# Will this change to a Trainium2 kernel pass its check?

The kernel runs 3 model parts in a row (whispe, codegen350, persimmon) on the 8 cores of one Trainium2 chip. It is written with Tile and Bass and kept as a source tree under src/, which a build step joins into one file. The check builds it, runs it in the instruction-level simulator with the race detector on, and compares the outputs with a reference. The source before the change passes.

## The change

~~~diff
--- a/src/codegen350/mlp.py
+++ b/src/codegen350/mlp.py
@@ -1,5 +1,5 @@
 from src.common.arena import Banks
-from src.common.env import ACT, BF16, P, RANKS
+from src.common.env import ACT, BF16, F32, P, RANKS
 from src.common.mlp import Partial, hidden, total
 from src.codegen350 import config as C
 def _cols(b):
@@ -21,12 +21,11 @@
         x.scatter(x.inbox.parts[self.b][:], self.part[:].rearrange("p s f -> p (s f)"))
 def finish(env, st, y0, b, bank):
     own = slice(b * C.BLOCK, (b + 1) * C.BLOCK)
-    ps, sums = env.arena.norm_bank(bank, "c_sum")
-    total(env, ps, env.exchange.inbox.parts[b][:].rearrange("p r (k i) -> p r k i", i=C.BLOCK), env.consts.ident, [y0[:, :, own]])
+    ps = env.arena.bank(bank, [P, C.KT, C.BLOCK], F32, "c_sum")
+    total(env, ps[:], env.exchange.inbox.parts[b][:].rearrange("p r (k i) -> p r k i", i=C.BLOCK), env.consts.ident, [y0[:, :, own]])
     for ct in range(C.KT):
         env.bias.onto_features("c.b_down", ps[:, ct, :], ct, True)
-    env.nc.vector.tensor_copy(st.y1[:, :, own], ps)
-    return sums
+    env.nc.vector.tensor_copy(st.y1[:, :, own], ps[:])
 def rows_out(env, st, bank):
     nc, y1 = env.nc, env.exchange.inbox.y1
     ps = env.arena.bank(bank, [C.OWN, C.DIM], BF16, "c_rows")
--- a/src/codegen350/norm_in.py
+++ b/src/codegen350/norm_in.py
@@ -1,7 +1,12 @@
+from src.common.env import F32, P
 from src.common.norms import norm_columns
 from src.codegen350 import config as C
-def norm_in(env, st, pool, y0, b, sums):
-    x = y0[:, :, b * C.BLOCK : (b + 1) * C.BLOCK]
-    yield from norm_columns(env, pool, sums, st.h_own[:, b, :, :], x, x, C.EPS)
-    env.exchange.gather(env.exchange.inbox.h[b][:].rearrange("p r k i -> p r (k i)"), st.h_own[:, b, :, :].rearrange("p k i -> p (k i)"))
+def norm_in(env, st, pool, y0, bank):
+    x = y0[:, :, : C.OWN]
+    sums = env.arena.bank(bank, [P, 2, C.OWN], F32, "c_ln")
+    def sent(first):
+        b, box = first // C.BLOCK, env.exchange.inbox
+        env.exchange.gather(box.h[b][:].rearrange("p r k i -> p r (k i)"), st.h_own[:, b, :, :].rearrange("p k i -> p (k i)"))
+    outs = {b * C.BLOCK: st.h_own[:, b, :, :] for b in (1, 0)}
+    yield from norm_columns(env, pool, sums, outs, x, x, C.EPS, sent)
 
--- a/src/common/arena.py
+++ b/src/common/arena.py
@@ -14,13 +14,13 @@
 _W3 = _row(_end(_W2), ("p.w_up", 32768), ("p.w_down", 32768))
 _HID = _row(0, *[(f"w.hid{b}", 2048) for b in BLOCKS])
 _P_ACT = _row(_W1["w.w_o"][0], ("p.hid", 4096), ("p.xn_own", 512), ("p.twice", 1024))
-_IN = _row(_end(_W3), *[(f"in.mix{b}", 512) for b in BLOCKS], *[(f"in.h{b}", 4096) for b in BLOCKS], *[(f"in.parts{b}", 4096) for b in BLOCKS], ("in.cols", 1024))
+_IN = _row(_end(_W3), ("in.mix0", 1024), ("in.mix1", 512), *[(f"in.h{b}", 4096) for b in BLOCKS], *[(f"in.parts{b}", 4096) for b in BLOCKS], ("in.cols", 1024))
 _FRONT = _row(_end(_IN), *[(f"w.x{t}", 2048) for t in range(6)], ("w.q", 1536), ("w.k", 1536), ("w.v", 1536), ("w.h", 12288))
 _SOFT = _row(_end(_IN), *[(f"w.p{i}", 1536) for i in BLOCKS], *[(f"w.pt{i}", 1536) for i in BLOCKS])
 _C_ACT = _row(_end(_IN), ("c.h_own", 1024), ("c.q", 1024), ("c.k", 1024), ("c.v", 1024), ("c.mix", 1024), ("c.hid", 4096),
               *[(f"c.p{i}", 1024) for i in range(2)], *[(f"c.pt{i}", 1024) for i in range(2)], ("c.y1", 1024))
 _PART = _row(_FRONT["w.h"][0], ("part0", 4096), ("part1", 4096), ("w.rows", 2048), ("c.rows", 2048))
-_BACK = _row(_end(_FRONT), *[(f"w.mix{b}", 512) for b in BLOCKS], ("w.x1", 3072), *[(f"w.h2_own{b}", 512) for b in BLOCKS], ("w.y0", 1536), ("w.own", 2048))
+_BACK = _row(_end(_FRONT), ("w.mix0", 1024), ("w.mix1", 512), ("w.x1", 3072), *[(f"w.h2_own{b}", 512) for b in BLOCKS], ("w.y0", 1536), ("w.own", 2048))
 _P_BACK = _row(_end(_FRONT), ("p.x_flat", 1024), ("p.y2", 1024), ("p.pos0", 1024), ("p.pos1", 1024))
 PLAN = {**_W1, **_W2, **_W3, **_HID, **_P_ACT, **_IN, **_FRONT, **_SOFT, **_C_ACT, **_PART, **_BACK, **_P_BACK}
 class Arena:
@@ -36,9 +36,6 @@
         return self.sbuf.tile(list(shape), dtype, name=name.replace(".", "_"), offset=at)
     def bank(self, first, shape, dtype, name):
         return self.psum.tile(list(shape), dtype, name=name, tag=f"bank{first}_{name}", offset=first * BANK)
-    def norm_bank(self, first, name):
-        both = self.bank(first, [128, 320], FLOAT32, name)
-        return both[:, :256].rearrange("p (k i) -> p k i", k=8), both[:, 256:].rearrange("p (j i) -> p j i", j=2)
 class Banks:
     def __init__(self, arena, firsts, name):
         self.arena, self.firsts, self.name, self.n = arena, firsts, name, 0
--- a/src/common/exchange.py
+++ b/src/common/exchange.py
@@ -5,7 +5,7 @@
 class Inbox:
     def __init__(self, env):
         a, nc = env.arena, env.nc
-        self.mix = [a.place(f"in.mix{b}", [P, RANKS, 32], BF16) for b in range(3)]
+        self.mix = [a.place(f"in.mix{g}", [P, RANKS, n], BF16) for g, n in enumerate((64, 32))]
         self.h = [a.place(f"in.h{b}", [P, RANKS, 8, 32], BF16) for b in range(3)]
         self.parts = [a.place(f"in.parts{b}", [P, RANKS, 256], BF16) for b in range(3)]
         self.cols = a.place("in.cols", [P, RANKS, 2, 32], BF16)
--- a/src/common/mlp.py
+++ b/src/common/mlp.py
@@ -34,8 +34,8 @@
             nc.scalar.copy(dst, src)
         else:
             nc.vector.tensor_copy(dst, src)
-def total(env, ps, parts, ident, more=()):
+def total(env, ps, parts, ident, more=(), start=True):
     terms = [parts[:, r, :] for r in range(8)] + list(more)
     for n, term in enumerate(terms):
-        env.nc.tensor.matmul(ps, ident[:], term, start=n == 0, stop=False, skip_group_check=True)
+        env.nc.tensor.matmul(ps, ident[:], term, start=start and n == 0, stop=False, skip_group_check=True)
 
--- a/src/common/norms.py
+++ b/src/common/norms.py
@@ -14,7 +14,7 @@
         env.nc.scalar.activation(out, turned, ACT.Identity, bias=bias, scale=gain)
     else:
         env.nc.vector.tensor_scalar(out, turned, gain, bias, op0=ALU.mult, op1=ALU.add)
-def norm_columns(env, pool, sums, out, x, x_bf16, eps):
+def norm_columns(env, pool, sums, outs, x, x_bf16, eps, sent):
     nc = env.nc
     _, tiles, n = x.shape
     dim = tiles * P
@@ -22,13 +22,17 @@
     for t in range(tiles):
         nc.tensor.matmul(sums[:, 0, :], env.consts.ones[:], x_bf16[:, t, :], start=t == 0, stop=t == tiles - 1)
     yield
-    c = pool.tile(wide, F32, name="lc_c")
+    c = pool.tile(wide, F32, name="lc_c", bufs=1)
     nc.vector.scalar_tensor_tensor(c[:], sums[:, 0, :].unsqueeze(1).broadcast_to(wide), -1.0 / dim, x, op0=ALU.mult, op1=ALU.add)
-    sq = pool.tile(wide, BF16, name="lc_sq")
+    sq = pool.tile(wide, BF16, name="lc_sq", bufs=1)
     nc.scalar.activation(sq[:], c[:], ACT.Square)
     for t in range(tiles):
         nc.tensor.matmul(sums[:, 1, :], env.consts.ones[:], sq[:, t, :], start=t == 0, stop=t == tiles - 1)
     yield
     h = rsqrt(env, pool, sums[:, 1, :], 1.0 / dim, eps)
-    nc.vector.scalar_tensor_tensor(out, c[:], -2.0, h[:].unsqueeze(1).broadcast_to(wide), op0=ALU.mult, op1=ALU.mult)
+    for first, out in outs.items():
+        part = slice(first, first + out.shape[2])
+        scale = h[:, part].unsqueeze(1).broadcast_to(list(out.shape))
+        nc.vector.scalar_tensor_tensor(out, c[:, :, part], -2.0, scale, op0=ALU.mult, op1=ALU.mult)
+        sent(first)
 
--- a/src/common/rsqrt.py
+++ b/src/common/rsqrt.py
@@ -4,8 +4,8 @@
 def rsqrt(env, pool, total, scale, eps):
     nc = env.nc
     shape = list(total.shape)
-    v, g, h, t = (pool.tile(shape, F32, name=f"rs_{n}") for n in "vght")
-    bits = pool.tile(shape, U32, name="rs_bits")
+    v, g, h, t = (pool.tile(shape, F32, name=f"rs_{n}", bufs=1) for n in "vght")
+    bits = pool.tile(shape, U32, name="rs_bits", bufs=1)
     nc.vector.tensor_scalar(v[:], total, scale, eps, op0=ALU.mult, op1=ALU.add)
     nc.vector.tensor_single_scalar(bits[:], v[:].bitcast(U32), 1, op=ALU.logical_shift_right)
     nc.vector.tensor_scalar(bits[:], bits[:], -1.0, float(MAGIC), op0=ALU.mult, op1=ALU.add)
--- a/src/persimmon/norm_in.py
+++ b/src/persimmon/norm_in.py
@@ -1,6 +1,8 @@
+from src.common.env import F32, P
 from src.common.norms import norm_columns
 from src.persimmon import config as C
-def norm_in(env, st, pool, y1, sums):
-    yield from norm_columns(env, pool, sums, st.xn_own[:], y1, y1, C.EPS)
-    env.exchange.gather(env.exchange.inbox.h[2][:].rearrange("p r k i -> p r (k i)"), st.xn_own[:].rearrange("p k i -> p (k i)"))
+def norm_in(env, st, pool, y1, bank):
+    sums = env.arena.bank(bank, [P, 2, C.BLOCK], F32, "p_ln")
+    send = lambda _: env.exchange.gather(env.exchange.inbox.h[2][:].rearrange("p r k i -> p r (k i)"), st.xn_own[:].rearrange("p k i -> p (k i)"))
+    yield from norm_columns(env, pool, sums, {0: st.xn_own[:]}, y1, y1, C.EPS, send)
 
--- a/src/schedule.py
+++ b/src/schedule.py
@@ -65,7 +65,7 @@
     warm(env, 3)
     norm.affine(2)
     project.turned("k", 2)
-    att = w_attention.attention(env, w, pool, (1, 0, 2))
+    att = w_attention.attention(env, w, pool, (2, 3, 0, 1, 4, 5))
     play(att)
     project.values(2)
     project.turned("q", 2)
@@ -73,49 +73,52 @@
 def whispe_attention(env, const, pool, w, att):
     fold = w_setup.fold(env, w, const)
     play((att, 2), fold)
-    for _ in range(5):
+    for _ in range(8):
         play(att, fold)
-    merge = w_merge.merge(env, w, pool, 1)
-    play(att, fold, merge, att, merge, att, merge, (att, 2))
     merge = w_merge.merge(env, w, pool, 0)
-    play(fold, merge, att, merge, att, merge)
+    play(merge, (att, 2), merge, att, merge, att, merge)
     drain(att, fold)
 def whispe_mlp(env, const, pool, w, c, p):
-    weave(chain(w_mlp.up(env, w, 1), w_mlp.down(env, w, 1, part(env, 0))), w_merge.merge(env, w, pool, 2), first=1)
+    warm = env.consts.warm
+    merge = w_merge.merge(env, w, pool, 1)
+    play(merge)
     c_setup.turn(env, c, const, pool)
+    warm(env, 4, 0)
+    fold = c_setup.fold(env, c, const)
+    weave(chain(w_mlp.up(env, w, 1), w_mlp.up(env, w, 0)), merge, every=2)
+    weave(w_mlp.down(env, w, 1, part(env, 0)), fold)
+    weave(w_mlp.down(env, w, 0, part(env, 1)), fold)
     c_setup.place(env, c)
-    fold = c_setup.fold(env, c, const)
-    play(fold)
-    weave(w_mlp.up(env, w, 0), chain(fold))
-    norm = codegen_norm(env, pool, w, c, 1, 6)
-    play((norm, 2))
-    weave(w_mlp.down(env, w, 0, part(env, 1)), norm)
+    finish = w_mlp.Finish(env, w, 0, 6)
+    up = w_mlp.up(env, w, 2)
+    play(up, up)
+    finish.take(1, True)
     p_setup.turn(env, p, const)
-    weave(w_mlp.up(env, w, 2), fold)
+    play(up, up)
+    finish.take(0, False)
+    finish.write()
+    norm = c_norm.norm_in(env, c, pool, w.y0, 7)
+    weave(w_mlp.down(env, w, 2, part(env, 0)), norm)
     drain(fold)
-def codegen_norm(env, pool, w, c, b, bank):
-    sums = w_mlp.finish(env, w, b, bank)
-    yield
-    yield from c_norm.norm_in(env, c, pool, w.y0, b, sums)
 def codegen(env, const, pool, w, c, p):
     project = c_qkv.Project(env, c, pool)
     fold = p_setup.fold(env, p, const)
-    norm = codegen_norm(env, pool, w, c, 0, 7)
-    play((norm, 2))
-    weave(chain(project.run(1), project.queries(1)), norm)
+    drain(project.run(1), project.queries(1))
     weave(c_mlp.up(env, c, 1), fold)
     drain(project.run(0))
     down = [c_mlp.Down(env, c, b, part(env, b)) for b in (0, 1)]
     weave(c_attention.attention(env, c, pool, 1), down[1].mlp())
     drain(down[1].attention())
-    weave(w_mlp.down(env, w, 2, part(env, 0)), fold)
-    sums = c_mlp.finish(env, c, w.y0, 1, 7)
+    drain(fold)
+    last = w_mlp.Finish(env, w, 1, 6)
+    last.take(2, True)
+    last.write()
+    c_mlp.finish(env, c, w.y0, 1, 7)
     p_setup.place(env, p)
     y1 = c.y1[:, :, 32:64]
-    weave(p_norm.norm_in(env, p, pool, y1, sums), project.queries(0))
+    weave(p_norm.norm_in(env, p, pool, y1, 6), project.queries(0))
     p_finish.send_residual(env, p, y1)
-    drain(fold, c_mlp.up(env, c, 0))
-    w_mlp.finish(env, w, 2, 6)
+    drain(c_mlp.up(env, c, 0))
     att = c_attention.attention(env, c, pool, 0)
     play((att, 2))
     weave(p_mlp.up(env, p), att)
--- a/src/whispe/attention.py
+++ b/src/whispe/attention.py
@@ -2,25 +2,26 @@
 from src.common.env import ALU, F32, P
 from src.common.softmax import Pipeline, Unit
 from src.whispe import config as C
-def attention(env, st, pool, blocks):
-    a, nc = env.arena, env.nc
+def attention(env, st, pool, order):
+    a, nc, box = env.arena, env.nc, env.exchange.inbox
     rings = (Ring(a, [f"w.{n}{i}" for i in range(3)]) for n in ("p", "pt"))
-    pipe = Pipeline(env, pool, Banks(a, (0, 2), "w_s"), Banks(a, (4, 5), "w_t"), *rings)
-    units, banks = [], {}
-    for b in blocks:
-        for qt in (2 * b, 2 * b + 1):
-            for h in range(C.HEADS_HERE):
-                units.append(Unit(st.q, st.k, st.v, h, C.HEAD_DIM, qt, C.TOKENS, False, lambda qt=qt: mixed(qt)))
+    pipe = Pipeline(env, pool, Banks(a, (0, 2), "w_s"), Banks(a, (4,), "w_t"), *rings)
+    units, banks, left = [], {}, [4, 2]
+    for qt in order:
+        for h in range(C.HEADS_HERE):
+            units.append(Unit(st.q, st.k, st.v, h, C.HEAD_DIM, qt, C.TOKENS, False, lambda qt=qt: mixed(qt)))
     def mixed(qt):
         if qt not in banks:
             banks[qt] = a.bank(6, [P, P], F32, "w_m")
         return banks[qt]
     def after(u):
-        if u.e.start:
-            b, first = u.qt // 2, u.qt % 2 * 4
-            out, src = st.mix[b][:, first : first + 4, :], mixed(u.qt)[:].rearrange("p (s i) -> p s i", s=4)
-            nc.vector.tensor_scalar(out, src, st.cols.col("b_v"), None, op0=ALU.add)
-            if first:
-                env.exchange.scatter(env.exchange.inbox.mix[b][:], st.mix[b][:].rearrange("p s i -> p (s i)"))
+        if u.e.start == 0:
+            return
+        g, b, first = u.qt // 4, u.qt // 2 % 2, u.qt % 2 * 4
+        out, src = st.mix[g][:, first : first + 4, b * C.BLOCK : (b + 1) * C.BLOCK], mixed(u.qt)[:].rearrange("p (s i) -> p s i", s=4)
+        nc.vector.tensor_scalar(out, src, st.cols.col("b_v"), None, op0=ALU.add)
+        left[g] -= 1
+        if not left[g]:
+            env.exchange.scatter(box.mix[g][:], st.mix[g][:].rearrange("p s i -> p (s i)"))
     return pipe.run(units, after, {-1: 3, 0: 5, 1: 2, 2: 2, **{i: 1 for i in range(3, 12)}})
 
--- a/src/whispe/config.py
+++ b/src/whispe/config.py
@@ -5,6 +5,7 @@
 BLOCK, BLOCKS = 32, 3
 SPAN = 256
 OWN = BLOCK * BLOCKS
+GROUPS = ((0, 64), (64, 96))
 KT = DIM // 128
 HT = HIDDEN // 8 // 128
 TT = TOKENS // 128
--- a/src/whispe/merge.py
+++ b/src/whispe/merge.py
@@ -1,19 +1,27 @@
-from src.common.env import BF16, P
+from src.common.env import BF16, F32, P
 from src.common.norms import norm_columns
 from src.whispe import config as C
-def merge(env, st, pool, b):
+def merge(env, st, pool, g):
     nc, box = env.nc, env.exchange.inbox
-    own = slice(b * C.BLOCK, (b + 1) * C.BLOCK)
-    y, sums = env.arena.norm_bank(7, "w_y")
+    first, last = C.GROUPS[g]
+    own = slice(first, last)
+    y = env.arena.bank(7, [P, C.KT, last - first], F32, "w_y")
     for ct in range(C.KT):
-        cols = slice(ct * P, (ct + 1) * P)
-        nc.tensor.matmul(y[:, ct, :], st.own[:, cols], env.consts.ident[: C.OWN, own], start=True, stop=False, skip_group_check=True)
+        nc.tensor.matmul(y[:, ct, :], st.own[:, ct * P : (ct + 1) * P], env.consts.ident[: C.OWN, own], start=ct == 0, stop=False, skip_group_check=True)
+    for ct in range(C.KT):
         env.bias.onto_features("w.b_o", y[:, ct, :], ct, False)
+    yield
+    for ct in range(C.KT):
         for r in range(C.KT):
-            nc.tensor.matmul(y[:, ct, :], st.w_o[:, r, cols], box.mix[b][:, r, :], start=False, stop=r == C.KT - 1, skip_group_check=True)
-    near = pool.tile([P, C.KT, C.BLOCK], BF16, name="x1_near")
-    nc.vector.tensor_copy(near[:], y)
-    nc.scalar.copy(st.x1[:, :, own], y)
-    yield from norm_columns(env, pool, sums, st.h2_own[b][:], st.x1[:, :, own], near[:], C.EPS)
-    env.exchange.gather(box.h[b][:].rearrange("p r k i -> p r (k i)"), st.h2_own[b][:].rearrange("p k i -> p (k i)"))
+            nc.tensor.matmul(y[:, ct, :], st.w_o[:, r, ct * P : (ct + 1) * P], box.mix[g][:, r, :], start=False, stop=r == C.KT - 1, skip_group_check=True)
+    near = pool.tile([P, C.KT, last - first], BF16, name="x1_near", bufs=1)
+    nc.vector.tensor_copy(near[:], y[:])
+    nc.scalar.copy(st.x1[:, :, own], y[:])
+    sums = env.arena.bank(5, [P, 2, last - first], F32, "w_ln")
+    blocks = {f - first: f // C.BLOCK for f in range(first, last, C.BLOCK)}
+    outs = {f: st.h2_own[b][:] for f, b in reversed(blocks.items())}
+    def sent(f):
+        b = blocks[f]
+        env.exchange.gather(box.h[b][:].rearrange("p r k i -> p r (k i)"), st.h2_own[b][:].rearrange("p k i -> p (k i)"))
+    yield from norm_columns(env, pool, sums, outs, st.x1[:, :, own], near[:], C.EPS, sent)
 
--- a/src/whispe/mlp.py
+++ b/src/whispe/mlp.py
@@ -10,14 +10,20 @@
     terms = [(st.w_down[:, ht, :], st.hid[b][:, ht, :]) for ht in range(C.HT)]
     yield from Partial(env, Banks(env.arena, banks, "w_dn"), part, C.KT, ("dve", "act")).add(terms, True, True)
     env.exchange.scatter(env.exchange.inbox.parts[b][:], part[:].rearrange("p s f -> p (s f)"))
-def finish(env, st, b, bank):
-    own = slice(b * C.BLOCK, (b + 1) * C.BLOCK)
-    ps, sums = env.arena.norm_bank(bank, "w_sum")
-    total(env, ps.rearrange("p k i -> p (k i)"), env.exchange.inbox.parts[b], env.consts.ident)
-    for ct in range(C.KT):
-        env.bias.onto_features("w.b_down", ps[:, ct, :], ct, True)
-    env.nc.vector.tensor_tensor(st.y0[:, :, own], ps, st.x1[:, :, own], op=ALU.add)
-    return sums
+class Finish:
+    def __init__(self, env, st, g, bank):
+        self.env, self.st = env, st
+        self.first, self.last = C.GROUPS[g]
+        self.ps = env.arena.bank(bank, [P, C.KT, self.last - self.first], F32, "w_sum")
+    def take(self, b, start):
+        at = b * C.BLOCK - self.first
+        parts = self.env.exchange.inbox.parts[b][:].rearrange("p r (k i) -> p r k i", i=C.BLOCK)
+        total(self.env, self.ps[:, :, at : at + C.BLOCK], parts, self.env.consts.ident, start=start)
+    def write(self):
+        own = slice(self.first, self.last)
+        for ct in range(C.KT):
+            self.env.bias.onto_features("w.b_down", self.ps[:, ct, :], ct, True)
+        self.env.nc.vector.tensor_tensor(self.st.y0[:, :, own], self.ps[:], self.st.x1[:, :, own], op=ALU.add)
 def rows_out(env, st, bank):
     nc, y0 = env.nc, env.exchange.inbox.y0
     ps = env.arena.bank(bank, [C.OWN, C.DIM], BF16, "w_rows")
--- a/src/whispe/setup.py
+++ b/src/whispe/setup.py
@@ -35,7 +35,7 @@
     st.h = a.place("w.h", [P, C.KT, C.TOKENS], BF16)
     st.q, st.k = (a.place(f"w.{n}", [P, C.TOKENS], BF16) for n in "qk")
     st.v = a.place("w.v", [P, C.TT, P], BF16)
-    st.mix = [a.place(f"w.mix{b}", [P, RANKS, C.BLOCK], BF16) for b in blocks]
+    st.mix = [a.place(f"w.mix{g}", [P, RANKS, b - a0], BF16) for g, (a0, b) in enumerate(C.GROUPS)]
     st.x1 = a.place("w.x1", [P, C.KT, C.OWN], F32)
     st.h2_own = [a.place(f"w.h2_own{b}", [P, C.KT, C.BLOCK], BF16) for b in blocks]
     st.y0 = a.place("w.y0", [P, C.KT, C.OWN], BF16)
~~~

## Review

The change regroups merge, norm and sum work into 64-column and 32-column groups. How does src/common/arena.py place the SBUF rows and banks, and which rows share bytes?

~~~text
$ cat -n src/common/arena.py | sed -n '1,60p'
1	from concourse import mybir
2	BANK, FLOAT32 = 2048, mybir.dt.float32
3	BLOCKS = range(3)
4	def _row(base, *items):
5	    out = {}
6	    for name, size in items:
7	        out[name] = (base, size)
8	        base += size
9	    return out
10	def _end(row):
11	    return max(a + n for a, n in row.values())
12	_W1 = _row(0, ("w.w_k", 2048), ("w.w_q", 2048), ("w.w_v", 2048), ("w.w_o", 16384), ("w.w_up", 8192), ("w.w_down", 8192))
13	_W2 = _row(_end(_W1), ("c.w_kqv", 6144), ("c.w_o", 2048), ("c.w_up", 8192), ("c.w_down", 8192))
14	_W3 = _row(_end(_W2), ("p.w_up", 32768), ("p.w_down", 32768))
15	_HID = _row(0, *[(f"w.hid{b}", 2048) for b in BLOCKS])
16	_P_ACT = _row(_W1["w.w_o"][0], ("p.hid", 4096), ("p.xn_own", 512), ("p.twice", 1024))
17	_IN = _row(_end(_W3), *[(f"in.mix{b}", 512) for b in BLOCKS], *[(f"in.h{b}", 4096) for b in BLOCKS], *[(f"in.parts{b}", 4096) for b in BLOCKS], ("in.cols", 1024))
18	_FRONT = _row(_end(_IN), *[(f"w.x{t}", 2048) for t in range(6)], ("w.q", 1536), ("w.k", 1536), ("w.v", 1536), ("w.h", 12288))
19	_SOFT = _row(_end(_IN), *[(f"w.p{i}", 1536) for i in BLOCKS], *[(f"w.pt{i}", 1536) for i in BLOCKS])
20	_C_ACT = _row(_end(_IN), ("c.h_own", 1024), ("c.q", 1024), ("c.k", 1024), ("c.v", 1024), ("c.mix", 1024), ("c.hid", 4096),
21	              *[(f"c.p{i}", 1024) for i in range(2)], *[(f"c.pt{i}", 1024) for i in range(2)], ("c.y1", 1024))
22	_PART = _row(_FRONT["w.h"][0], ("part0", 4096), ("part1", 4096), ("w.rows", 2048), ("c.rows", 2048))
23	_BACK = _row(_end(_FRONT), *[(f"w.mix{b}", 512) for b in BLOCKS], ("w.x1", 3072), *[(f"w.h2_own{b}", 512) for b in BLOCKS], ("w.y0", 1536), ("w.own", 2048))
24	_P_BACK = _row(_end(_FRONT), ("p.x_flat", 1024), ("p.y2", 1024), ("p.pos0", 1024), ("p.pos1", 1024))
25	PLAN = {**_W1, **_W2, **_W3, **_HID, **_P_ACT, **_IN, **_FRONT, **_SOFT, **_C_ACT, **_PART, **_BACK, **_P_BACK}
26	class Arena:
27	    def __init__(self, env, stack):
28	        self.sbuf = stack.enter_context(env.tc.tile_pool(name="arena", bufs=1))
29	        self.psum = stack.enter_context(env.tc.psum_pool(name="banks", bufs=1))
30	    def place(self, name, shape, dtype):
31	        at, size = PLAN[name]
32	        n = {"bfloat16": 2, "float32": 4}[dtype.name]
33	        for d in shape[1:]:
34	            n *= d
35	        assert n <= size, (name, n, size)
36	        return self.sbuf.tile(list(shape), dtype, name=name.replace(".", "_"), offset=at)
37	    def bank(self, first, shape, dtype, name):
38	        return self.psum.tile(list(shape), dtype, name=name, tag=f"bank{first}_{name}", offset=first * BANK)
39	    def norm_bank(self, first, name):
40	        both = self.bank(first, [128, 320], FLOAT32, name)
41	        return both[:, :256].rearrange("p (k i) -> p k i", k=8), both[:, 256:].rearrange("p (j i) -> p j i", j=2)
42	class Banks:
43	    def __init__(self, arena, firsts, name):
44	        self.arena, self.firsts, self.name, self.n = arena, firsts, name, 0
45	    def next(self):
46	        return self.firsts[self.n % len(self.firsts)]
47	    def take(self, shape, dtype):
48	        first = self.next()
49	        self.n += 1
50	        return self.arena.bank(first, shape, dtype, self.name)
51	class Ring:
52	    def __init__(self, arena, names):
53	        self.arena, self.names, self.n = arena, names, 0
54	    def take(self, shape, dtype):
55	        self.n += 1
56	        return self.arena.place(self.names[(self.n - 1) % len(self.names)], shape, dtype)
~~~

Placement: in.mix0 takes 1024 and in.mix1 512 where three rows of 512 lay, so both totals are 1536. In what order does src/schedule.py play the stages?

~~~text
$ cat -n src/schedule.py | sed -n '1,80p'
1	from src.codegen350 import attention as c_attention
2	from src.codegen350 import mlp as c_mlp
3	from src.codegen350 import norm_in as c_norm
4	from src.codegen350 import qkv as c_qkv
5	from src.codegen350 import setup as c_setup
6	from src.common.env import BF16, P, RANKS
7	from src.common.exchange import Exchange
8	from src.common.order import chain, drain, play, weave
9	from src.common.stream import Stream
10	from src.common.vectors import BiasRows
11	from src.persimmon import finish as p_finish
12	from src.persimmon import mlp as p_mlp
13	from src.persimmon import norm_in as p_norm
14	from src.persimmon import setup as p_setup
15	from src.whispe import attention as w_attention
16	from src.whispe import merge as w_merge
17	from src.whispe import mlp as w_mlp
18	from src.whispe import norm_in as w_norm
19	from src.whispe import qkv as w_qkv
20	from src.whispe import setup as w_setup
21	def run(env, stack, const, pool):
22	    env.stream, env.bias = Stream(env), BiasRows(env, const, 1024)
23	    w, c, p = w_setup.load(env, const), c_setup.load_small(env, const), p_setup.load_small(env, const)
24	    c_setup.load(env, c)
25	    p_setup.load(env, p)
26	    env.exchange = Exchange(env, stack, 24)
27	    w_setup.place(env, w)
28	    with env.tc.manual_schedule():
29	        env.consts.warm(env, 26)
30	        att = whispe_front(env, const, pool, w)
31	        w_setup.place_hidden(env, w)
32	        whispe_attention(env, const, pool, w, att)
33	        whispe_mlp(env, const, pool, w, c, p)
34	        codegen(env, const, pool, w, c, p)
35	        persimmon(env, w, c, p)
36	def part(env, n):
37	    return env.arena.place(f"part{n % 2}", [P, RANKS, 256], BF16)
38	def whispe_front(env, const, pool, w):
39	    norm, project, warm = w_norm.NormIn(env, w, pool), w_qkv.Project(env, w), env.consts.warm
40	    w_setup.turn_gains(env, w, const)
41	    norm.moments(0)
42	    norm.normalize(0)
43	    norm.moments(1)
44	    norm.normalize(1)
45	    for tt in (2, 3, 4):
46	        norm.moments(tt)
47	    norm.turn(0, 2)
48	    warm(env, 2)
49	    norm.affine(0)
50	    w_setup.turn(env, w, const)
51	    norm.normalize(2)
52	    norm.normalize(3)
53	    norm.moments(5)
54	    project.turned("k", 0)
55	    project.turned("q", 0)
56	    project.values(0)
57	    norm.turn(1, 2)
58	    norm.affine(1)
59	    norm.normalize(4)
60	    norm.normalize(5)
61	    project.turned("k", 1)
62	    project.turned("q", 1)
63	    project.values(1)
64	    norm.turn(2, 2)
65	    warm(env, 3)
66	    norm.affine(2)
67	    project.turned("k", 2)
68	    att = w_attention.attention(env, w, pool, (1, 0, 2))
69	    play(att)
70	    project.values(2)
71	    project.turned("q", 2)
72	    return att
73	def whispe_attention(env, const, pool, w, att):
74	    fold = w_setup.fold(env, w, const)
75	    play((att, 2), fold)
76	    for _ in range(5):
77	        play(att, fold)
78	    merge = w_merge.merge(env, w, pool, 1)
79	    play(att, fold, merge, att, merge, att, merge, (att, 2))
80	    merge = w_merge.merge(env, w, pool, 0)
~~~

The change puts c_setup.turn and p_setup.turn between steps of merge and Finish that hold PSUM banks 7 and 6. Which banks does each use of Banks, bank and warm in src/ take?

~~~text
$ grep -rnE 'Banks\(|\.bank\(|\bwarm\(|norm_bank|bank=|psum|banks' src
src/schedule.py:29:        env.consts.warm(env, 26)
src/schedule.py:48:    warm(env, 2)
src/schedule.py:65:    warm(env, 3)
src/common/arena.py:29:        self.psum = stack.enter_context(env.tc.psum_pool(name="banks", bufs=1))
src/common/arena.py:38:        return self.psum.tile(list(shape), dtype, name=name, tag=f"bank{first}_{name}", offset=first * BANK)
src/common/arena.py:39:    def norm_bank(self, first, name):
src/common/arena.py:40:        both = self.bank(first, [128, 320], FLOAT32, name)
src/common/arena.py:50:        return self.arena.bank(first, shape, dtype, self.name)
src/common/mlp.py:3:def hidden(env, banks, w, src, tiles, evacuate):
src/common/mlp.py:7:        ps = banks.take([P, SPAN], F32)
src/common/mlp.py:13:    def __init__(self, env, banks, part, tiles, engines):
src/common/mlp.py:15:        self.banks, self.open = banks, {}
src/common/mlp.py:19:            ps = self.open.get(pair) or self.banks.take([P, 2, SPAN], F32)
src/common/consts.py:17:    def warm(self, env, n, bank=7):
src/common/consts.py:18:        ps = env.arena.bank(bank, [P, 512], F32, "warm") if n else None
src/common/softmax.py:47:            self.env.consts.warm(self.env, (warm or {}).get(i, 0), self.turns.next())
src/whispe/norm_in.py:9:        self.banks = Banks(env.arena, range(4), "turn")
src/whispe/norm_in.py:26:        self.turned = [self.banks.take([P, C.KT // 2, C.SPAN], BF16) for _ in range(2)]
src/whispe/norm_in.py:28:            env.consts.warm(env, warm)
src/whispe/mlp.py:5:def up(env, st, b, banks=(0, 1)):
src/whispe/mlp.py:8:    return hidden(env, Banks(env.arena, banks, "w_up"), st.w_up, lambda kt: env.exchange.inbox.h[b][:, :, kt, :], C.HT, gelu)
src/whispe/mlp.py:9:def down(env, st, b, part, banks=(2, 3, 4, 5)):
src/whispe/mlp.py:11:    yield from Partial(env, Banks(env.arena, banks, "w_dn"), part, C.KT, ("dve", "act")).add(terms, True, True)
src/whispe/mlp.py:15:    ps, sums = env.arena.norm_bank(bank, "w_sum")
src/whispe/mlp.py:23:    ps = env.arena.bank(bank, [C.OWN, C.DIM], BF16, "w_rows")
src/whispe/setup.py:45:    ps = env.arena.bank(7, [P, C.HT], F32, "fold")
src/whispe/setup.py:56:    st.cols = turn_rows(env, const, env.arena.bank(7, [P, 128], BF16, "cols"), st.rows, st.spans, "w")
src/whispe/merge.py:7:    y, sums = env.arena.norm_bank(7, "w_y")
src/whispe/attention.py:8:    pipe = Pipeline(env, pool, Banks(a, (0, 2), "w_s"), Banks(a, (4, 5), "w_t"), *rings)
src/whispe/attention.py:9:    units, banks = [], {}
src/whispe/attention.py:15:        if qt not in banks:
src/whispe/attention.py:16:            banks[qt] = a.bank(6, [P, P], F32, "w_m")
src/whispe/attention.py:17:        return banks[qt]
src/whispe/qkv.py:7:        self.banks = Banks(env.arena, (4, 5, 6, 7), "qkv")
src/whispe/qkv.py:12:        ps = self.banks.take([P, C.SPAN], F32)
src/whispe/qkv.py:21:        ps = self.banks.take([P, 2, P], F32)
src/persimmon/mlp.py:11:    return hidden(env, Banks(env.arena, (4, 5, 6), "p_up"), st.w_up[:, : C.KH, :], lambda kt: env.exchange.inbox.h[2][:, :, kt, :], C.HT, square_relu)
src/persimmon/mlp.py:14:    banks = Banks(env.arena, (4, 5, 0, 1), "p_dn")
src/persimmon/mlp.py:17:        ps = banks.take([P, 512], F32)
src/persimmon/setup.py:22:    st.cols = turn_rows(env, const, env.arena.bank(7, [P, 128], BF16, "cols"), st.rows, st.spans, "p")
(55 lines in all)
~~~

The change narrows the turning banks of attention from (4, 5) to (4,). How does src/common/softmax.py take and evacuate these banks, and does a handle outlive the next take?

~~~text
$ cat -n src/common/softmax.py | sed -n '1,80p'
1	from src.common.env import ACT, ALU, AXIS, BF16, F32, P
2	CHUNK = 512
3	class Unit:
4	    def __init__(self, q, k, v, head, head_dim, qt, keys, causal, out):
5	        self.q, self.k, self.v, self.qt, self.keys, self.causal, self.out = q, k, v, qt, keys, causal, out
6	        self.e = slice(head * head_dim, (head + 1) * head_dim)
7	        self.tiles = keys // P
8	class Pipeline:
9	    def __init__(self, env, pool, scores, turns, p, pt):
10	        self.env, self.pool = env, pool
11	        self.scores, self.turns, self.p, self.pt = scores, turns, p, pt
12	    def score(self, u):
13	        nc, c = self.env.nc, self.env.consts
14	        u.s = self.scores.take([P, u.keys], F32)
15	        for a in range(0, u.keys, CHUNK):
16	            z = min(u.keys, a + CHUNK)
17	            last = u.causal and z == u.keys
18	            nc.tensor.matmul(u.s[:, a:z], u.q[u.e, u.qt * P : (u.qt + 1) * P], u.k[u.e, a:z], start=True, stop=not last, skip_group_check=u.causal)
19	        if u.causal:
20	            nc.tensor.matmul(u.s[:, u.keys - P :], c.ident[:], c.mask[:], start=False, stop=True, skip_group_check=True)
21	    def exp(self, u):
22	        nc = self.env.nc
23	        low, total, inv = (self.pool.tile([P, 1], F32, name=f"sm_{n}", bufs=3) for n in ("low", "sum", "inv"))
24	        nc.vector.reduce_max(low[:], u.s[:], axis=AXIS.X, negate=True)
25	        u.p = self.p.take([P, u.keys], BF16)
26	        nc.scalar.activation(u.p[:], u.s[:], ACT.Exp, bias=low[:], accum_out=total[:])
27	        u.total, u.inv = total, inv
28	    def divide(self, u):
29	        nc = self.env.nc
30	        nc.vector.reciprocal(u.inv[:], u.total[:])
31	        nc.vector.tensor_scalar(u.p[:], u.p[:], u.inv[:], None, op0=ALU.mult)
32	    def turn(self, u):
33	        nc = self.env.nc
34	        turned = self.turns.take([P, u.tiles, P], BF16)
35	        for rt in range(u.tiles):
36	            nc.tensor.transpose(turned[:, rt, :], u.p[:, rt * P : (rt + 1) * P], self.env.consts.ident[:])
37	        u.pt = self.pt.take([P, u.tiles, P], BF16)
38	        nc.scalar.copy(u.pt[:], turned[:])
39	    def mix(self, u):
40	        for rt in range(u.tiles):
41	            self.env.nc.tensor.matmul(u.out()[u.e, :], u.v[:, rt, u.e], u.pt[:, rt, :], start=rt == 0, stop=rt == u.tiles - 1)
42	    def run(self, units, after, warm=None):
43	        n = len(units)
44	        for i in range(-2, n + 1):
45	            if i + 2 < n:
46	                self.score(units[i + 2])
47	            self.env.consts.warm(self.env, (warm or {}).get(i, 0), self.turns.next())
48	            if 0 <= i + 1 < n:
49	                self.exp(units[i + 1])
50	            if 0 <= i < n:
51	                self.divide(units[i])
52	            if 0 <= i - 1:
53	                self.mix(units[i - 1])
54	                after(units[i - 1])
55	            if 0 <= i < n:
56	                self.turn(units[i])
57	            yield i
~~~

The grep showed fold and cols on bank 7, where merge keeps w_y. The change starts a bank once (start=ct == 0) and lets later columns accumulate without a start. What do docs/ say about the start flag of a matmul and the zero region?

~~~text
$ grep -rnE 'start=|start flag|zero region|pending|accumulat' docs
(library or docs, not printed)
~~~

Softmax at lines 34 and 38 evacuates each turned tile before the next take, and engines/06-advanced-details.md line 154 says that on TRN2 a start clears the written bits of the destination's 2 KiB bank in the 32-partition quadrants that the matmul writes. When does w_setup.fold take bank 7, against w_y held over attention steps?

~~~text
$ cat -n src/whispe/setup.py | sed -n '1,75p'
1	from concourse import bass
2	from src.common.env import ALU, BF16, F32, P, RANKS
3	from src.common.fold import fold_bias, fold_gain
4	from src.common.vectors import load_rows, turn_rows
5	from src.whispe import config as C
6	class State:
7	    pass
8	def load(env, const):
9	    nc, a = env.nc, env.arena
10	    st = State()
11	    w = lambda n: env.ins["whispe_" + n]
12	    sec = env.stream.section("whispe")
13	    st.x = [a.place(f"w.x{tt}", [P, C.DIM], BF16) for tt in range(C.TT)]
14	    for tt in range(C.TT):
15	        sec.add(st.x[tt], st.x[tt][:], w("x")[tt * P : (tt + 1) * P, :])
16	    st.g_a, st.b_a = (const.tile([P, C.KT], BF16, name=f"w_{n}") for n in ("g_a", "b_a"))
17	    for n in ("g_a", "b_a"):
18	        sec.add(getattr(st, n), getattr(st, n)[:], w(n).rearrange("(p t) -> p t", t=C.KT), nc.scalar)
19	    for n in ("w_k", "w_q", "w_v"):
20	        t = a.place(f"w.{n}", [P, C.KT, P], BF16)
21	        sec.add(t, t[:], w(n).rearrange("(p t) n -> p t n", t=C.KT))
22	        setattr(st, n, t)
23	    st.rows, st.spans = load_rows(const, sec, {k: w(k) for k in ("b_q", "b_k", "b_v", "g_m", "b_m", "b_up")}, "w", nc.scalar)
24	    for n in ("b_o", "b_down"):
25	        env.bias.add_load(sec, f"w.{n}", w(n), None)
26	    st.own = a.place("w.own", [C.OWN, C.DIM], BF16)
27	    own = [bass.ds(env.rank * C.BLOCK + b * C.BLOCK * RANKS, C.BLOCK) for b in range(C.BLOCKS)]
28	    sec.group(st.own, [(st.own[b * C.BLOCK : (b + 1) * C.BLOCK, :], w("x")[own[b], :]) for b in range(C.BLOCKS)])
29	    for n, pieces in (("w_up", 2), ("w_o", 4), ("w_down", 2)):
30	        setattr(st, n, sec.weight(f"w.{n}", w(n), pieces))
31	    sec.issue()
32	    return st
33	def place(env, st):
34	    a, blocks = env.arena, range(C.BLOCKS)
35	    st.h = a.place("w.h", [P, C.KT, C.TOKENS], BF16)
36	    st.q, st.k = (a.place(f"w.{n}", [P, C.TOKENS], BF16) for n in "qk")
37	    st.v = a.place("w.v", [P, C.TT, P], BF16)
38	    st.mix = [a.place(f"w.mix{b}", [P, RANKS, C.BLOCK], BF16) for b in blocks]
39	    st.x1 = a.place("w.x1", [P, C.KT, C.OWN], F32)
40	    st.h2_own = [a.place(f"w.h2_own{b}", [P, C.KT, C.BLOCK], BF16) for b in blocks]
41	    st.y0 = a.place("w.y0", [P, C.KT, C.OWN], BF16)
42	def place_hidden(env, st):
43	    st.hid = [env.arena.place(f"w.hid{b}", [P, C.HT, C.SPAN], BF16) for b in range(C.BLOCKS)]
44	def fold(env, st, const):
45	    ps = env.arena.bank(7, [P, C.HT], F32, "fold")
46	    fold_bias(env, ps, st.w_up, st.cols.exact("b_m"))
47	    st.b_up = const.tile([P, C.HT], F32, name="w_b_up")
48	    env.nc.vector.tensor_tensor(st.b_up[:], ps[:], st.cols.col("b_up"), op=ALU.add)
49	    yield
50	    yield from fold_gain(env, st.w_up, st.cols.col("g_m"), "pool")
51	def turn_gains(env, st, const):
52	    st.gain, st.bias = (const.tile([P, C.KT], F32, name=f"w_{n}_a32") for n in ("g", "b"))
53	    env.nc.vector.tensor_copy(st.gain[:], st.g_a[:])
54	    env.nc.vector.tensor_copy(st.bias[:], st.b_a[:])
55	def turn(env, st, const):
56	    st.cols = turn_rows(env, const, env.arena.bank(7, [P, 128], BF16, "cols"), st.rows, st.spans, "w")
57	    st.b_q = const.tile([P, 1], F32, name="w_b_q")
58	    env.nc.vector.tensor_scalar(st.b_q[:], st.cols.col("b_q"), C.SCALE, None, op0=ALU.mult)
~~~

The bank listing was cut at 40 lines and did not show codegen350. Which bank does c_setup.turn take, now that it runs between the first step of merge(1) and its second?

~~~text
$ cat -n src/codegen350/setup.py | sed -n '1,75p'
1	from src.common.consts import make_pair_swap
2	from src.common.env import ALU, BF16, F32, P
3	from src.common.fold import fold_bias, fold_gain
4	from src.common.vectors import load_rows, turn_rows
5	from src.codegen350 import config as C
6	class State:
7	    pass
8	def load_small(env, const):
9	    st = State()
10	    w = lambda n: env.ins["codegen350_" + n]
11	    sec = env.stream.section("codegen_small")
12	    st.rows, st.spans = load_rows(const, sec, {k: w(k) for k in ("g_a", "b_a", "b_up")}, "c", None)
13	    env.bias.add_load(sec, "c.b_down", w("b_down"), None)
14	    st.tables = {}
15	    for n in ("cos", "sin"):
16	        st.tables[n] = const.tile([P, C.TT, C.ROTATED // 2], BF16, name=f"{n}_rows")
17	        sec.add(st.tables[n], st.tables[n][:], w(n).rearrange("(t p) j -> p t j", p=P), None)
18	    sec.issue()
19	    return st
20	def load(env, st):
21	    w = lambda n: env.ins["codegen350_" + n]
22	    sec = env.stream.section("codegen")
23	    st.w_kqv = env.arena.place("c.w_kqv", [P, C.KT, 3 * P], BF16)
24	    src = lambda n: w(n).rearrange("(t p) n -> p t n", p=P)
25	    sec.group(st.w_kqv, [(st.w_kqv[:, :, n * P : (n + 1) * P], src(f"w_{x}")) for n, x in enumerate("kqv")])
26	    for n, pieces in (("w_up", 4), ("w_o", 1), ("w_down", 4)):
27	        setattr(st, n, sec.weight(f"c.{n}", w(n), pieces))
28	    sec.issue(depth=3)
29	def turn(env, st, const, pool):
30	    nc = env.nc
31	    st.cols = turn_rows(env, const, env.arena.bank(7, [P, 128], BF16, "cols"), st.rows, st.spans, "c")
32	    for (name, rows), rest in zip(st.tables.items(), (1.0, 0.0)):
33	        wide = pool.tile([P, C.TT, P], BF16, name="table_wide", bufs=1)
34	        nc.gpsimd.memset(wide[:], rest)
35	        for h in range(C.HEADS_HERE):
36	            pair = wide[:, :, h * C.HEAD_DIM : h * C.HEAD_DIM + C.ROTATED].rearrange("p t (j two) -> p t j two", two=2)
37	            for two in range(2):
38	                nc.gpsimd.tensor_copy(pair[:, :, :, two], rows[:])
39	        turned = env.arena.bank(7, [P, C.TT, P], BF16, "table")
40	        for t in range(C.TT):
41	            nc.tensor.transpose(turned[:, t, :], wide[:, t, :], env.consts.ident[:])
42	        table = const.tile([P, C.TOKENS], BF16, name=f"c_{name}")
43	        nc.vector.tensor_copy(table[:], turned[:].rearrange("p t q -> p (t q)"))
44	        setattr(st, name, table)
45	    st.swap = make_pair_swap(env, const, env.consts.ident, C.HEADS_HERE, C.HEAD_DIM, C.ROTATED)
46	def fold(env, st, const):
47	    ps = env.arena.bank(7, [P, 3 + C.HT], F32, "fold")
48	    fold_bias(env, ps[:, :3], st.w_kqv, st.cols.exact("b_a"))
49	    fold_bias(env, ps[:, 3:], st.w_up, st.cols.exact("b_a"))
50	    st.bias = const.tile([P, 3 + C.HT], F32, name="c_bias")
51	    env.nc.vector.tensor_copy(st.bias[:, :3], ps[:, :3])
52	    env.nc.vector.tensor_scalar(st.bias[:, 1:2], ps[:, 1:2], C.SCALE, None, op0=ALU.mult)
53	    env.nc.vector.tensor_tensor(st.bias[:, 3:], ps[:, 3:], st.cols.col("b_up"), op=ALU.add)
54	    yield
55	    yield from fold_gain(env, st.w_kqv, st.cols.col("g_a"))
56	    yield from fold_gain(env, st.w_up, st.cols.col("g_a"))
57	def place(env, st):
58	    a = env.arena
59	    st.h_own = a.place("c.h_own", [P, C.BLOCKS, C.KT, C.BLOCK], BF16)
60	    st.q, st.k, st.mix = (a.place(f"c.{n}", [P, C.TOKENS], BF16) for n in ("q", "k", "mix"))
61	    st.v = a.place("c.v", [P, C.TT, P], BF16)
62	    st.hid = a.place("c.hid", [P, C.HT, C.TOKENS], BF16)
63	    st.y1 = a.place("c.y1", [P, C.KT, C.OWN], BF16)
~~~

c_setup.turn takes bank 7 for cols (line 31) and table (line 39), while merge(1) holds w_y open in bank 7 after its first step. Which pages of the docs state how Tile treats a pool tile with a fixed offset and when a tile is released?

~~~text
$ grep -rnE 'offset=|overlapping tile|released|deadlock|manual_schedule' docs
(library or docs, not printed)
~~~

The docs grep pointed to docs/trainium-docs/programming-models/02-tile.md lines 48 to 65 and 184. What becomes of a tile that is used again after the first write of an overlapping later tile?

~~~text
$ cat -n docs/trainium-docs/programming-models/02-tile.md | sed -n '44,100p'
(library or docs, not printed)
~~~

Line 184 of the same page opens the section on manual schedules. Does an engine order written in the kernel lead to a refusal when a wait for the last user of an overlapped tile closes a cycle?

~~~text
$ cat -n docs/trainium-docs/programming-models/02-tile.md | sed -n '182,212p'
(library or docs, not printed)
~~~

02-tile.md line 48 states that tiles placed with offset= may overlap, and that the first write of such a tile is held back until every tile that was written before it on the same bytes has been used for the last time. Line 206 states that in a manual schedule an instruction whose pool slot is freed only by a later instruction of the same engine ends the compile in a reported deadlock. The hold of w_y across c_setup.turn rests on the body of merge. What does src/whispe/merge.py do before the change between taking bank 7 and its first yield?

~~~text
$ cat -n src/whispe/merge.py | sed -n '1,19p'
1	from src.common.env import BF16, P
2	from src.common.norms import norm_columns
3	from src.whispe import config as C
4	def merge(env, st, pool, b):
5	    nc, box = env.nc, env.exchange.inbox
6	    own = slice(b * C.BLOCK, (b + 1) * C.BLOCK)
7	    y, sums = env.arena.norm_bank(7, "w_y")
8	    for ct in range(C.KT):
9	        cols = slice(ct * P, (ct + 1) * P)
10	        nc.tensor.matmul(y[:, ct, :], st.own[:, cols], env.consts.ident[: C.OWN, own], start=True, stop=False, skip_group_check=True)
11	        env.bias.onto_features("w.b_o", y[:, ct, :], ct, False)
12	        for r in range(C.KT):
13	            nc.tensor.matmul(y[:, ct, :], st.w_o[:, r, cols], box.mix[b][:, r, :], start=False, stop=r == C.KT - 1, skip_group_check=True)
14	    near = pool.tile([P, C.KT, C.BLOCK], BF16, name="x1_near")
15	    nc.vector.tensor_copy(near[:], y)
16	    nc.scalar.copy(st.x1[:, :, own], y)
17	    yield from norm_columns(env, pool, sums, st.h2_own[b][:], st.x1[:, :, own], near[:], C.EPS)
18	    env.exchange.gather(box.h[b][:].rearrange("p r k i -> p r (k i)"), st.h2_own[b][:].rearrange("p k i -> p (k i)"))
~~~

The open question for the check: does the bank 7 cycle of merge(1) and c_setup.turn stop the build?

## Verdict

1. The change splits merge: the first step takes w_y in bank 7 and writes own and bias terms, yields, and later adds the w_o products and reads w_y. Before, src/whispe/merge.py lines 7 to 16 wrote and read y before any yield.
2. The new whispe_mlp plays merge(1) once, then calls c_setup.turn, which takes cols (src/codegen350/setup.py line 31) and table (line 39) in bank 7, each at offset 7 * 2048 (src/common/arena.py line 38).
3. 02-tile.md line 48: the transpose into cols waits for the last use of w_y. Those uses, the w_o matmuls and the copies to near and x1, are written later. manual_schedule (src/schedule.py line 28) lists no engines, so PE keeps the written order: the transpose stands ahead of the matmuls it waits for. Line 206 gives such an order "Deadlock detected!". Nothing read breaks this cycle.
4. Closed: in.mix0 and in.mix1 take 1024 + 512 = 3 * 512 bytes, as before. On TRN2 a start clears the written bits of the destination's bank in the 32-partition quadrants written (06-advanced-details.md line 154); the first matmul into w_y writes all P partitions, so one start serves all its columns. Turned tiles are evacuated (softmax.py line 38) before the next take. w_setup.fold takes bank 7 and writes it before its first yield, ahead of merge(0).
5. Open, weighed lower: the p tiles over w.x1. The build likely stops before this runs.

Forecast: deadlock.

## The check

~~~text
tile_stack_whispe_codegen350_persimmon.py: 32 modules, 1135 lines
E   concourse.bass_interp.DeadlockException: Deadlock detected!
E   Tile cols_1197 (needed by I-1198, InstMatmult from src/common/vectors.py:23) is waiting for a slot of tag 'bank7_cols' of pool 'banks' (bufs=1); live tiles on the bytes of that tag's free slots: w_y_1180.
E   Tile table_wide_1216 (needed by I-1217, InstMemset from src/codegen350/setup.py:34) is waiting for a slot of tag 'table_wide' (without tag= or offset=, a tile's tag is its name) of pool 'scratch' (bufs=1); all of that tag's slots are held by table_wide_1203.
E   If the tiles on a line above must be live at the same time, raise bufs= for their tag or give some of them another tag.
E   If tiles on the same bytes must be live at the same time, give one of them other bytes, for example with offset= or a larger ring window.
Core 0 deadlocked waiting for tile slot cols_1197 (space=PSUM, bytes=262144, tag=Some("bank7_cols_banks_105")) in I-1198
Core 0 deadlocked waiting for tile slot table_wide_1216 (space=SB, bytes=131072, tag=Some("table_wide_scratch_111")) in I-1217
(cores stuck: [0]; every core's waits and its program are in check.log)
1 failed
~~~

## Finding the cause

The build named cols_1197 and w_y_1180 on bank 7, which answers the question of the verdict: the cycle stops the build. The table_wide line names a second wait. Open is whether the order turn, then the first step of merge(1), builds and passes.

The message names cols_1197, taken in bank 7 by c_setup.turn (src/codegen350/setup.py line 31) and first written by the transpose at src/common/vectors.py line 23, and w_y_1180 as the live tile on its bytes. In the changed whispe_mlp, play(merge) runs the first step of merge(1), which writes the own and bias terms into w_y in bank 7 and yields. c_setup.turn then takes cols and table in the same bank. The transpose into cols waits for the last use of w_y, the w_o matmuls and the copies out, but these are written later in the manual schedule: the matmuls stand on PE behind that transpose, and the copies, on the vector and scalar engines, read what they sum. The wait for table_wide_1216 follows from it: table_wide_1203 is read by transposes that stand behind the blocked one on PE. The new line play(merge) ahead of c_setup.turn set it off.

~~~diff
--- a/src/schedule.py
+++ b/src/schedule.py
@@ -81,8 +81,8 @@
 def whispe_mlp(env, const, pool, w, c, p):
     warm = env.consts.warm
     merge = w_merge.merge(env, w, pool, 1)
+    c_setup.turn(env, c, const, pool)
     play(merge)
-    c_setup.turn(env, c, const, pool)
     warm(env, 4, 0)
     fold = c_setup.fold(env, c, const)
     weave(chain(w_mlp.up(env, w, 1), w_mlp.up(env, w, 0)), merge, every=2)
~~~

The build likely completes, since cols and both table tiles leave bank 7 before w_y of merge(1) is written, and c_setup.fold takes bank 7 after that merge is drained. The 8 cores then likely run without a race, and the outputs likely match the reference.

~~~text
tile_stack_whispe_codegen350_persimmon.py: 32 modules, 1135 lines
Relative error of output 0 in the simulator: 3.471e-03
Relative error of output 1 in the simulator: 5.088e-03
Relative error of output 2 in the simulator: 5.969e-03
1 passed
~~~

The fix was run again with one part left out at a time (lines of the changed kernel):
- src/schedule.py:84: needed; without it: E   AttributeError: 'codegen350_setup__State' object has no attribute 'cols'
- src/schedule.py:85: needed; without it: E   concourse.bass_interp.DeadlockException: Deadlock detected!

## Why

In src/schedule.py the change plays the first step of merge(1), which writes w_y in bank 7 and yields, and then calls c_setup.turn, whose PE transpose writes cols in bank 7. That transpose waits for the last use of w_y, while the w_o matmuls into w_y stand behind it on PE in the manual schedule. The build stopped with "Deadlock detected!", naming cols_1197 as waiting and w_y_1180 as live on its bytes. With turn moved ahead of that first step the check passed. The message also lists table_wide_1216; no run isolates that wait.

To carry away: in the order that failed, c_setup.turn wrote cols between two steps of one merge that use the same w_y tile, whereas in the source before the change and in the passing version it stands between no two steps of one merge.

Read before the verdict: src/common/arena.py:1-60, src/schedule.py:1-80, src/common/softmax.py:1-80, src/whispe/setup.py:1-75, src/codegen350/setup.py:1-75, docs/trainium-docs/programming-models/02-tile.md:44-100, docs/trainium-docs/programming-models/02-tile.md:182-212, src/whispe/merge.py:1-19.
